# Will this change to a Trainium2 kernel pass its check?

The kernel runs 4 model parts in a row (falcon, t5enc, olmo, t5dec) on the 8 cores of one Trainium2 chip. It is written with Tile and Bass and kept as a source tree under src/, which a build step joins into one file. The check builds it, runs it in the instruction-level simulator with the race detector on, and compares the outputs with a reference. The source before the change passes.

## The change

~~~diff
--- a/src/common/planner.py
+++ b/src/common/planner.py
@@ -116,8 +116,8 @@
             prev = self.op(f"{name}.{step}", ways, [prev or after, *deps], prio, opens=opens)
             first = first or prev
         return first, prev
-    def load(self, name, mbytes, loads, deps=(), prio=0, pace=None, lag=2.3, parts=False, after=None):
-        how = lambda: dict(after=after()) if after else {}
+    def load(self, name, mbytes, loads, deps=(), prio=0, pace=None, lag=2.3, parts=False, after=None, depth=None):
+        how = lambda: {**(dict(after=after()) if after else {}), **(dict(depth=depth) if depth else {})}
         emit = lambda: (self.stream.load_parts if parts else self.stream.load)(loads, **how())
         return self.op(name, {"sp": (load_us(mbytes), emit)}, deps, prio, lag=lag, pace=pace)
     def send(self, name, emit, deps, prio, lag):
--- a/src/common/stream.py
+++ b/src/common/stream.py
@@ -1,3 +1,5 @@
+from collections import Counter, deque
+from concourse import mybir
 from src.common.config import P
 from src.common.order import behind, see
 class Load:
@@ -13,24 +15,27 @@
     return vector.rearrange("(o c) -> o c", o=1)
 def on_all(vector):
     return vector.unsqueeze(0).broadcast_to((P, *vector.shape))
-def _one_run(src):
-    *outer, (step, size) = [tuple(dim) for dim in src.ap][1:]
-    for outer_step, outer_size in reversed(outer):
-        if outer_step != step * size:
-            return False
-        size *= outer_size
-    return True
+def pieces(out, src):
+    size = P * mybir.dt.size(out.dtype)
+    for n in out.shape[1:]:
+        size *= n
+    if out.shape[0] < P or size < 3 << 17:
+        return size, [(out, src)]
+    n = 2 if size < 3 << 18 else 4
+    starts = {2: (0, 64), 4: (0, 64, 32, 96)}[n]
+    return size // n, [(out[at : at + P // n], src[at : at + P // n]) for at in starts]
 class Stream:
-    RING, SIDE, DESC = 16, 4, 1024
+    RING, SIDE = 16, 4
+    FLIGHT = 1 << 20
     def __init__(self, tc):
         self.tc, self.nc = tc, tc.nc
         sems = lambda name, count: [tc.alloc_semaphore(f"{name}{n}") for n in range(count)]
         self.ring, self.side = sems("ring", self.RING), sems("side", self.SIDE)
         self.turn = {id(self.ring): 0, id(self.side): 0}
-    def load(self, loads, *, depth=RING, desc=DESC, gate=(), after=None):
+    def load(self, loads, *, depth=RING, flight=FLIGHT, gate=(), after=None):
         if gate:
             see(self.nc.sync, gate)
-        section = self._section(loads, self.nc.sync, self.ring, depth, desc)
+        section = self._section(loads, self.nc.sync, self.ring, depth, flight)
         if after is not None:
             behind(self.tc, section, after, "leave the DMA engines to what comes first")
         return section
@@ -40,26 +45,30 @@
             last = self.nc.sync.dma_start(out=out, in_=src)
         return last
     def aside(self, loads, queue):
-        return self._section(loads, queue, self.side, self.SIDE, self.DESC)
+        return self._section(loads, queue, self.side, self.SIDE, self.FLIGHT)
     def soft(self, out, in_):
         return self.nc.gpsimd.dma_start(out=out, in_=in_)
-    def _section(self, loads, queue, ring, depth, desc):
+    def _section(self, loads, queue, ring, depth, flight):
         first = self.turn[id(ring)]
         self.turn[id(ring)] = (first + len(loads)) % depth
-        turns = [(ring[(first + n) % depth], one) for n, one in enumerate(loads)]
-        ends = [one.ends() for one in loads]
-        count, done = {}, {}
-        for sem, one in turns:
-            count[sem.name] = count.get(sem.name, 0) + 16
+        sems = [ring[(first + n) % depth] for n in range(len(loads))]
+        work = [pieces(*one.ends()) for one in loads]
+        count, done = Counter(), {}
+        for sem, one, (_, parts) in zip(sems, loads, work):
+            count[sem.name] += 16 * len(parts)
             done[sem, count[sem.name]] = [one.tile]
         count.clear()
+        flying = deque()
         with self.tc.tile_critical(done=done, name="stream"):
             section = self.tc.active_crit_inst
-            for n, ((sem, _), (out, src)) in enumerate(zip(turns, ends)):
-                if count.get(sem.name):
+            for sem, (size, parts) in zip(sems, work):
+                if count[sem.name]:
                     queue.wait_ge(sem, count[sem.name])
-                how = dict(max_dma_last_dim=desc) if _one_run(src) else {}
-                queue.dma_start(out=out, in_=src, **how).then_inc(sem, 16)
-                count[sem.name] = count.get(sem.name, 0) + 16
+                for out, src in parts:
+                    while flying and sum(one[0] for one in flying) + size > flight:
+                        queue.wait_ge(*flying.popleft()[1:])
+                    queue.dma_start(out=out, in_=src).then_inc(sem, 16)
+                    count[sem.name] += 16
+                    flying.append((size, sem, count[sem.name]))
         return section
 
--- a/src/falcon/mlp.py
+++ b/src/falcon/mlp.py
@@ -8,7 +8,8 @@
 from src.falcon.start import column
 def _plan_parts(k, key, shape, src, name, deps, prio, pace):
     loads = k.filled_parts(f"{name}_", 4, shape, lambda part: lambda: by_blocks(src(part)), key)
-    ops = [k.load(f"{name}.{part}", 0.5, [one], deps, prio=prio, pace=pace) for part, one in enumerate(loads)]
+    how = dict(prio=prio, pace=pace, depth=2)
+    ops = [k.load(f"{name}.{part}", 0.5, [one], deps, **how) for part, one in enumerate(loads)]
     return [one.tile for one in loads], ops
 def plan_load_w_up(k, q, deps, prio, pace=None):
     def rows(i):
--- a/src/olmo/config.py
+++ b/src/olmo/config.py
@@ -10,7 +10,6 @@
 SM_SCALE = 0.088388348
 YC = CW // 2
 YW = YC + 2
-LOAD_DEPTH = 4
 def input_shard_spec():
     cols = (None, ALL8)
     return {
--- a/src/olmo/plan.py
+++ b/src/olmo/plan.py
@@ -1,7 +1,7 @@
 from src.common.arena import X_AT, Plan
 from src.common.config import CW, D, KB, KD, P, block
 from src.common.stream import Load, by_blocks, one_row
-from src.olmo.config import E, F, LOAD_DEPTH
+from src.olmo.config import E, F
 SBUF = dict(
     xT=0,
     w_q0=32, w_q1=36, w_k0=40, w_k1=44, w_v0=48, w_v1=52, ang4=56, comb=57,
@@ -40,7 +40,7 @@
         for h in range(2):
             loads.append(s.filled(f"{m}{h}", [P, 8, CW], src[h]))
             s.w |= {(m, 8 * h + k): loads[-1].tile[:, k, :] for k in range(8)}
-    s.stream.load(loads, depth=LOAD_DEPTH)
+    s.stream.load(loads)
 def wo_load(s):
     wo = s.filled("wo", [P, KD, CW], s.ins["w_o"].rearrange("(h e) n -> e h n", e=E))
     s.wo = wo.tile
@@ -56,11 +56,9 @@
             for r in range(lo, hi):
                 s.wgu[j, r], s.wgu_tile[j, r] = t[:, r - lo, :, :], t
     return loads
-def down_loads(s):
+def down_loads(s, qs):
     src = by_blocks(s.ins["w_down"])
-    loads = [s.filled(f"wd{q}", [P, 2, D], src[:, block(q, 2), :]) for q in range(4)]
-    s.wd = [one.tile for one in loads]
+    loads = [s.filled(f"wd{q}", [P, 2, D], src[:, block(q, 2), :]) for q in qs]
+    s.wd += [one.tile for one in loads]
     return loads
-def load_behind(s, gate, loads):
-    s.stream.load(loads, depth=LOAD_DEPTH, gate=[gate])
 
--- a/src/olmo/stages.py
+++ b/src/olmo/stages.py
@@ -10,7 +10,7 @@
 from src.olmo.ffn import down, down_late_last, finish_hidden, gate_up, gate_up_open
 from src.olmo.final import add_partials, fold, norm_and_add, rows_to_all, rows_to_rank0, square_rows
 from src.olmo.oproj import o_project, own_rows, own_sums, x_part, y_norm, y_part
-from src.olmo.plan import down_loads, first_loads, gate_up_loads, load_behind, plan, wo_load
+from src.olmo.plan import down_loads, first_loads, gate_up_loads, plan, wo_load
 from src.olmo.qkv import project, rope_tables, rotate, send_statistics, sum_squares, transpose_x
 from src.olmo.spreads import gain_rows, make_constants, make_late_constants, spread_angles, spread_gains
 class Decoder(Layer):
@@ -29,7 +29,7 @@
     s.v = [s.tile(f"v{i}", [P, CW]) for i in range(NT)]
     s.sm = [s.tile(f"sm{i}", [P, 8], F32) for i in range(NT)]
     s.sc, s.pr, s.pn, s.pts, s.x2ps, s.yn, s.gu, s.fs, s.gu_fresh = {}, {}, {}, {}, {}, {}, {}, {}, set()
-    s.wgu, s.wgu_tile = {}, {}
+    s.wgu, s.wgu_tile, s.wd = {}, {}, []
     s.qr = [s.tile(f"qr{i}", [P, CW], F32) for i in range(NT)]
     s.kr = [s.tile(f"kr{i}", [P, CW], F32) for i in range(NT)]
 def open_block(s):
@@ -53,6 +53,7 @@
     transpose_x(s, 1)
     v = s.vps = [s.bank("v", [P, CW], n=i) for i in range(NT)]
     load()
+    s.stream.load(wo_load(s))
     project(s, q[0], "w_q", 0, range(8, KD))
     sum_squares(s, q[0], 0, 0)
     for i in range(NT):
@@ -82,7 +83,7 @@
     act, dve = s.nc.scalar.copy, s.nc.vector.tensor_copy
     fill("statistics")
     qk_scales(s)
-    load_behind(s, s.ssq_all[:], wo_load(s) + gate_up_loads(s, (0, 1)))
+    s.stream.load(gate_up_loads(s, (0, 1)), gate=[s.ssq_all[:]])
     kh = [scale_keys(s, i, s.kr[i]) for i in range(NT)]
     qh = [scale_queries(s, i, s.qr[i]) for i in range(NT)]
     open_scores(s, 0)
@@ -118,7 +119,7 @@
     mt = mix_heads(s, 1)
     send_mix(s, 1, mt)
     make_late_constants(s)
-def output_projection(s, fill):
+def output_projection(s, fill, stores):
     s.ys = []
     fill("attended")
     x_part(s, 0)
@@ -130,7 +131,9 @@
             s.keep_warm(3, 6)
     fill("y")
     x_part(s, 1)
-    load_behind(s, s.y_all[0][:], gate_up_loads(s, (1, 2, 3, 4, 5, 6, 8)) + down_loads(s))
+    s.stream.load(gate_up_loads(s, (1, 2, 3, 4, 5, 6, 8)) + down_loads(s, range(2)), gate=[s.y_all[0][:]])
+    stores()
+    s.stream.load(down_loads(s, range(2, 4)))
     s.plan.leave(0)
     open_sum = s.x2ps[1, 0][:].rearrange("p a b -> p (a b)")
     keep_warm(s.nc, 1, open_sum, s.const.zeros, start=False, stop=False, skip_group_check=True)
--- a/src/schedule.py
+++ b/src/schedule.py
@@ -14,9 +14,8 @@
     ("olmo", olmo.early),
     ("t5enc", t5enc.rows),
     ("olmo", olmo.queries_keys_values, ("t5dec", t5dec.early_weight)),
-    ("t5enc", t5enc.stores),
     ("olmo", olmo.attention, ("t5dec", t5dec.fill)),
-    ("olmo", olmo.output_projection, ("t5dec", t5dec.fill)),
+    ("olmo", olmo.output_projection, ("t5dec", t5dec.fill), ("t5enc", t5enc.stores)),
     ("t5dec", t5dec.early),
     ("olmo", olmo.hidden),
     ("olmo", olmo.down_and_rows, ("t5dec", t5dec.fill), ("t5dec", t5dec.share)),
--- a/src/t5dec/config.py
+++ b/src/t5dec/config.py
@@ -18,9 +18,9 @@
         "w_gate": cols, "w_up": cols, "w_down": cols, "mem": ("hbm", None), "g_c": (ALL8,), "g_m": (ALL8,),
     }
 UNITS_EARLY = {
-    "statistics": "T0 T1 T2", "attended": "T3", "mix": "K0 *2", "y": "K1", "norm": "v0", "rows": "w0 K2",
+    "statistics": "T0 T1 T2", "attended": "T3", "mix": "K0 *2", "y": "K1", "norm": "", "rows": "K2 K3",
 }
-UNITS_B = "K3 X0 V1 V2 G0 V3 K4"
+UNITS_B = "V0 X0 V1 V2 G0 V3 K4"
 UNITS_C = ("K5", "K6 K7 V4 V5")
 UNITS_X = ("v6 w6", "v7 w7", "", "")
 WARM_K, WARM_S, WARM_V = 1, 5, 2
--- a/src/t5dec/plan.py
+++ b/src/t5dec/plan.py
@@ -33,9 +33,10 @@
 def source_loads(st):
     return [one for n in range(4) for one in mem(st, n)]
 def first_loads(st):
-    return square(st, "wcv") + row(st, "g_a", D) + square(st, "wq") + square(st, "wk") + square(st, "wv")
+    return row(st, "g_a", D) + square(st, "wq") + square(st, "wk") + square(st, "wv")
 def next_loads(st):
-    return row(st, "g_c", CW) + row(st, "g_m", CW) + square(st, "wo") + square(st, "wcq") + ffn(st, 0)
+    gains = row(st, "g_c", CW) + row(st, "g_m", CW)
+    return square(st, "wcv") + gains + square(st, "wo") + square(st, "wcq") + ffn(st, 0)
 def ffn(st, n):
     slots = lambda src: by_rows(st.ins[src])[:, 4 * n : 4 * n + 4, :]
     return [st.filled(f"{name}{n}", [P, 4, FL], slots(src)) for name, src in (("wg", "w_gate"), ("wu", "w_up"))]
--- a/src/t5dec/stages.py
+++ b/src/t5dec/stages.py
@@ -32,16 +32,13 @@
 def fill(st, wait):
     if wait == "mix":
         st.tile("kT", [P, 2, S])
-    if wait == "norm":
-        st.tile("v", [P, RT, CW])
     units(st, UNITS_EARLY[wait], wait if wait in UNIT_BANKS else "tail")
 def early(st):
     st.stream.load(first_loads(st))
 def share(st):
     share_tiles(st, range(OWN_TILES))
 def early_rest(st):
-    theirs = [st.t[f"memT{n}"][:] for n in range(OWN_TILES, RT)]
-    st.stream.load(next_loads(st), gate=theirs)
+    st.stream.load(next_loads(st), gate=st.prog.next_x.rows)
 def open_block(st):
     names = ("mix1_all", "u1_all", "u2_all")
     st.mix1_all, st.u1_all, st.u2_all = (st.tile(name, [P, KD, T]) for name in names)
@@ -58,6 +55,7 @@
 def self_attention(st):
     [st.x] = st.prog.next_x.rows
     own_columns(st.nc.gpsimd, st.tile("xs", [P, CW])[:], st.x, st.prog.pid(st.nc.gpsimd))
+    st.tile("v", [P, RT, CW])
     gains(st, "g_a", [P, KD], "o (p k) -> o k p")
     ssq = x_squares(st)
     x_transposed(st)
~~~

## Review

The change rewrites the Stream class, drops the olmo load depth of 4, moves t5enc stores behind an olmo load and moves the t5dec value tile. The question here is how src/common/stream.py picks a semaphore, counts on it and declares done.

~~~text
$ cat -n src/common/stream.py | sed -n '1,70p'
1	from src.common.config import P
2	from src.common.order import behind, see
3	class Load:
4	    def __init__(self, tile, src, out=None):
5	        self.tile, self.src, self.out = tile, src, tile[:] if out is None else out
6	    def ends(self):
7	        return self.out, self.src() if callable(self.src) else self.src
8	def by_rows(matrix):
9	    return matrix.rearrange("(p k) c -> p k c", p=P)
10	def by_blocks(matrix):
11	    return matrix.rearrange("(k p) c -> p k c", p=P)
12	def one_row(vector):
13	    return vector.rearrange("(o c) -> o c", o=1)
14	def on_all(vector):
15	    return vector.unsqueeze(0).broadcast_to((P, *vector.shape))
16	def _one_run(src):
17	    *outer, (step, size) = [tuple(dim) for dim in src.ap][1:]
18	    for outer_step, outer_size in reversed(outer):
19	        if outer_step != step * size:
20	            return False
21	        size *= outer_size
22	    return True
23	class Stream:
24	    RING, SIDE, DESC = 16, 4, 1024
25	    def __init__(self, tc):
26	        self.tc, self.nc = tc, tc.nc
27	        sems = lambda name, count: [tc.alloc_semaphore(f"{name}{n}") for n in range(count)]
28	        self.ring, self.side = sems("ring", self.RING), sems("side", self.SIDE)
29	        self.turn = {id(self.ring): 0, id(self.side): 0}
30	    def load(self, loads, *, depth=RING, desc=DESC, gate=(), after=None):
31	        if gate:
32	            see(self.nc.sync, gate)
33	        section = self._section(loads, self.nc.sync, self.ring, depth, desc)
34	        if after is not None:
35	            behind(self.tc, section, after, "leave the DMA engines to what comes first")
36	        return section
37	    def load_parts(self, loads):
38	        for one in loads:
39	            out, src = one.ends()
40	            last = self.nc.sync.dma_start(out=out, in_=src)
41	        return last
42	    def aside(self, loads, queue):
43	        return self._section(loads, queue, self.side, self.SIDE, self.DESC)
44	    def soft(self, out, in_):
45	        return self.nc.gpsimd.dma_start(out=out, in_=in_)
46	    def _section(self, loads, queue, ring, depth, desc):
47	        first = self.turn[id(ring)]
48	        self.turn[id(ring)] = (first + len(loads)) % depth
49	        turns = [(ring[(first + n) % depth], one) for n, one in enumerate(loads)]
50	        ends = [one.ends() for one in loads]
51	        count, done = {}, {}
52	        for sem, one in turns:
53	            count[sem.name] = count.get(sem.name, 0) + 16
54	            done[sem, count[sem.name]] = [one.tile]
55	        count.clear()
56	        with self.tc.tile_critical(done=done, name="stream"):
57	            section = self.tc.active_crit_inst
58	            for n, ((sem, _), (out, src)) in enumerate(zip(turns, ends)):
59	                if count.get(sem.name):
60	                    queue.wait_ge(sem, count[sem.name])
61	                how = dict(max_dma_last_dim=desc) if _one_run(src) else {}
62	                queue.dma_start(out=out, in_=src, **how).then_inc(sem, 16)
63	                count[sem.name] = count.get(sem.name, 0) + 16
64	        return section
~~~

Lines 46 to 64 show that the old section counts each ring semaphore from zero and waits for the previous transfer on it. The hazards are a partial-count wait on a shared semaphore, and tile bytes of moved loads. The question here is which docs lines explain waits on several transfers that share one semaphore.

~~~text
$ grep -rnE 'done=|tile_critical|semaphore race|more than one (DMA|transfer)|in flight|same semaphore' docs
(library or docs, not printed)
~~~

The matches pointed to docs/trainium-docs/engines/05-dma-engines.md line 152 on shared semaphores. The question here is what that page says of intermediate values on a semaphore that two transfers in flight share.

~~~text
$ cat -n docs/trainium-docs/engines/05-dma-engines.md | sed -n '138,170p'
(library or docs, not printed)
~~~

Lines 147 to 152 of the DMA page say that a wait for an intermediate multiple of 16 can pass before the earlier transfer has landed when two in flight share a semaphore. The question here is whether library kernels wait for an intermediate count while later transfers on the same semaphore fly.

~~~text
$ grep -rnE 'wait_ge\(.*(16 \*|\* 16|DMA_INC|filled|stage_sem)' lib/concourse
(library or docs, not printed)
~~~

The grep pointed to lib/concourse/kernels/custom_comms/ring_reducescatter.py lines 363 and 378, where a wait may be for an intermediate count. The question here is whether later transfers on that semaphore are in flight at that wait.

~~~text
$ cat -n lib/concourse/kernels/custom_comms/ring_reducescatter.py | sed -n '345,418p'
(library or docs, not printed)
~~~

Lines 375 to 378 of ring_reducescatter.py wait for the earlier write before the next, because the vector engine's wait to reuse a slot would otherwise count mixed pieces of several unfinished writes, so the flight wait stays open as a race. The question here is what src/olmo/stages.py does around lines 20 to 99 in the load order.

~~~text
$ cat -n src/olmo/stages.py | sed -n '20,99p'
20	    first_loads(s)
21	    make_constants(s)
22	    s.const.make("identf", "causal", "onesf")
23	def start(s):
24	    s.x, s.xown = s.prog.next_x.rows, s.prog.next_x.own
25	    s.nc.scalar.preload_act_table_set("natural_log_exp_and_others")
26	    s.xT = s.tile("xT", [P, KD, T])
27	    s.stat, s.rsc = s.tile("stat", [P, 4], F32), s.tile("rsc", [P, 4], F32)
28	    s.qT, s.kT = s.tile("qT", [P, H, T]), s.tile("kT", [P, H, T])
29	    s.v = [s.tile(f"v{i}", [P, CW]) for i in range(NT)]
30	    s.sm = [s.tile(f"sm{i}", [P, 8], F32) for i in range(NT)]
31	    s.sc, s.pr, s.pn, s.pts, s.x2ps, s.yn, s.gu, s.fs, s.gu_fresh = {}, {}, {}, {}, {}, {}, {}, {}, set()
32	    s.wgu, s.wgu_tile = {}, {}
33	    s.qr = [s.tile(f"qr{i}", [P, CW], F32) for i in range(NT)]
34	    s.kr = [s.tile(f"kr{i}", [P, CW], F32) for i in range(NT)]
35	def open_block(s):
36	    s.ex.settle_all()
37	    s.mix_all = [s.tile(f"mix_all{i}", [P, N_CORES, H, P]) for i in range(NT)]
38	    s.y_all = [s.tile(f"y_all{i}", [P, N_CORES, YW], F32) for i in range(NT)]
39	    s.y_own = [s.tile(f"y_own{i}", [P, YW], F32) for i in range(NT)]
40	    s.part_all0 = s.tile("part_all0", [P, N_CORES, CW])
41	    s.part_all1 = [s.tile(f"part_all1_{n}", [P, 512], key="part_all1", plus=n * KB) for n in range(4)]
42	    s.ex.open(16, [*s.mix_all, *s.y_all, *s.y_own, s.part_all0, *s.part_all1])
43	def queries_keys_values(s, load):
44	    start(s)
45	    s.ssq_all = s.tile("ssq_all", [4 * N_CORES, P], F32)
46	    s.ex.land(s.ssq_all)
47	    transpose_x(s, 0)
48	    q = [s.bank("q", [P, CW], n=0)]
49	    project(s, q[0], "w_q", 0, range(0, 8))
50	    spread_angles(s)
51	    spread_gains(s)
52	    gain_rows(s)
53	    transpose_x(s, 1)
54	    v = s.vps = [s.bank("v", [P, CW], n=i) for i in range(NT)]
55	    load()
56	    project(s, q[0], "w_q", 0, range(8, KD))
57	    sum_squares(s, q[0], 0, 0)
58	    for i in range(NT):
59	        rope_tables(s, i, "q", s.gq)
60	        rope_tables(s, i, "k", s.gk)
61	    rotate(s, q[0], "q", 0, s.qr[0])
62	    q.append(s.bank("q", [P, CW], n=1))
63	    project(s, q[1], "w_q", 1)
64	    sum_squares(s, q[1], 1, 0)
65	    rotate(s, q[1], "q", 1, s.qr[1])
66	    k = [s.bank("k", [P, CW], n=i) for i in range(NT)]
67	    project(s, k[0], "w_k", 0)
68	    sum_squares(s, k[0], 0, 1)
69	    rotate(s, k[0], "k", 0, s.kr[0])
70	    project(s, k[1], "w_k", 1)
71	    sum_squares(s, k[1], 1, 1)
72	    rotate(s, k[1], "k", 1, s.kr[1])
73	    project(s, v[0], "w_v", 0, range(0, 4))
74	    send_statistics(s)
75	    open_block(s)
76	    project(s, v[0], "w_v", 0, range(4, KD))
77	    s.nc.scalar.copy(s.v[0][:], v[0][:])
78	def send_mix(s, i, mt):
79	    flat = lambda t, dims: t[:].rearrange(f"p {dims}h t -> p {dims}(h t)")
80	    s.ex.exchange(f"mix{i}", flat(s.mix_all[i], "r "), flat(mt, ""), BY_SENDER)
81	def attention(s, fill):
82	    act, dve = s.nc.scalar.copy, s.nc.vector.tensor_copy
83	    fill("statistics")
84	    qk_scales(s)
85	    load_behind(s, s.ssq_all[:], wo_load(s) + gate_up_loads(s, (0, 1)))
86	    kh = [scale_keys(s, i, s.kr[i]) for i in range(NT)]
87	    qh = [scale_queries(s, i, s.qr[i]) for i in range(NT)]
88	    open_scores(s, 0)
89	    project(s, s.vps[1], "w_v", 1, range(0, 5))
90	    for i in range(NT):
91	        heads_T(s, "keys", kh[i], s.kT, i, dve)
92	        heads_T(s, "queries", qh[i], s.qT, i, act)
93	    scores(s, 0)
94	    open_scores(s, 1)
95	    scores(s, 1)
96	    row_max(s, 0, 0)
97	    row_max(s, 0, 1)
98	    exponentials(s, 0, 0)
99	    exponentials(s, 0, 1)
~~~

The moved wo load of olmo needs its bytes free. The question here is what src/olmo/plan.py gives as addresses.

~~~text
$ cat -n src/olmo/plan.py | sed -n '1,66p'
1	from src.common.arena import X_AT, Plan
2	from src.common.config import CW, D, KB, KD, P, block
3	from src.common.stream import Load, by_blocks, one_row
4	from src.olmo.config import E, F, LOAD_DEPTH
5	SBUF = dict(
6	    xT=0,
7	    w_q0=32, w_q1=36, w_k0=40, w_k1=44, w_v0=48, w_v1=52, ang4=56, comb=57,
8	    prob0=32, prob1=33, qh0=35, kh0=35.5, qh1=36, kh1=36.5, wo=56,
9	    x2T=32, hT=40, part=44, yn0=44, yn1=48, late=56,
10	    w_gate=64, w_up=96,
11	    **{f"{name}{i}": 88 + 4 * i + n for i in range(2) for n, name in enumerate(("ca_q", "sa_q", "ca_k", "sa_k"))},
12	    rot_a=120, rot_b=121, qr0=122, qr1=123, kr0=124, kr1=125,
13	    mix_all1=132, part_all0=136,
14	    wd0=0, wd1=140, wd2=148, wd3=156,
15	)
16	LANDING = dict(y_all0=4160, y_all1=4160, y_own0=544, y_own1=544, ssq_all=512, part_all1=4 * KB)
17	BANKS = dict(
18	    xt=(4, 5, 6, 7), q=(0, 2), k=(1, 3), v=(4, 5), ang=3, gb=(1, 2), gm=7, st=6,
19	    tot=6, keys=(0, 4), queries=(1, 7), sc=((2, 3), (6, 0)), pt=((4, 1), (4, 5)), mx=((2, 3), (6, 7)),
20	    x2=((0, 1, 2, 3), (4, 5, 6, 7)), y=(4, 5), gu=range(8),
21	    dn=(((0,), (1,), (2,), (3,)), ((5,), (6,), (7, 2), (5, 3))),
22	    oss=(6, 0), ft=(7, 2), fo=(5, 1),
23	)
24	def plan():
25	    fixed, at = {name: int(at * KB) for name, at in SBUF.items()}, 180 * KB
26	    fixed["mix_all0"] = X_AT["t5dec"]
27	    for name, size in LANDING.items():
28	        fixed[name], at = at, at + size
29	    return Plan(fixed, [(16 * KB, 20 * KB), (at, 204 * KB + 896), (20 * KB, 31 * KB)], BANKS)
30	def first_loads(s):
31	    ins = s.ins
32	    s.grow, s.gm8, s.ang4 = s.tile("grow", [1, 3, CW]), s.tile("gm8", [8, CW]), s.tile("ang4", [64, 2, 4, 64])
33	    loads = [Load(s.grow, one_row(ins[m]), s.grow[:, j, :]) for j, m in enumerate(("g_qn", "g_kn", "g_a2"))]
34	    loads.append(Load(s.gm8, ins["g_m2"].rearrange("(b c) -> b c", b=8)))
35	    angles = lambda m: ins[m].rearrange("(a b) e -> a b e", b=4)
36	    loads += [Load(s.ang4, angles(m), s.ang4[:, j, :, :]) for j, m in enumerate(("cos", "sin"))]
37	    s.w = {}
38	    for m in ("w_q", "w_k", "w_v"):
39	        src = ins[m].rearrange("(h p k) n -> h p k n", p=P, k=8)
40	        for h in range(2):
41	            loads.append(s.filled(f"{m}{h}", [P, 8, CW], src[h]))
42	            s.w |= {(m, 8 * h + k): loads[-1].tile[:, k, :] for k in range(8)}
43	    s.stream.load(loads, depth=LOAD_DEPTH)
44	def wo_load(s):
45	    wo = s.filled("wo", [P, KD, CW], s.ins["w_o"].rearrange("(h e) n -> e h n", e=E))
46	    s.wo = wo.tile
47	    return [wo]
48	def gate_up_loads(s, cuts):
49	    loads = []
50	    views = [s.ins[m].rearrange("(r p i) n -> p r i n", p=P, i=2) for m in ("w_gate", "w_up")]
51	    for lo, hi in zip(cuts, cuts[1:]):
52	        for j, key in enumerate(("w_gate", "w_up")):
53	            name, src = f"w{'gu'[j]}{lo}", views[j][:, lo:hi, :, :]
54	            loads.append(s.filled(name, [P, hi - lo, 2, F], src, key=key, plus=lo * 4 * F))
55	            t = loads[-1].tile
56	            for r in range(lo, hi):
57	                s.wgu[j, r], s.wgu_tile[j, r] = t[:, r - lo, :, :], t
58	    return loads
59	def down_loads(s):
60	    src = by_blocks(s.ins["w_down"])
61	    loads = [s.filled(f"wd{q}", [P, 2, D], src[:, block(q, 2), :]) for q in range(4)]
62	    s.wd = [one.tile for one in loads]
63	    return loads
64	def load_behind(s, gate, loads):
65	    s.stream.load(loads, depth=LOAD_DEPTH, gate=[gate])
~~~

Plan line 8 puts wo at 56 and line 45 gives it KD by CW per partition, where line 7 has ang4 at 56 and comb at 57. The question here is where src/olmo reads ang4 and comb, before or after the moved wo load.

~~~text
$ grep -rnE 'ang4|comb\b|"late"|def rope_tables|def spread_angles|s\.rows_at|"comb"' src/olmo
src/olmo/stages.py:158:    s.late = s.tile("late", [P, 4, CW], F32)
src/olmo/plan.py:7:    w_q0=32, w_q1=36, w_k0=40, w_k1=44, w_v0=48, w_v1=52, ang4=56, comb=57,
src/olmo/plan.py:32:    s.grow, s.gm8, s.ang4 = s.tile("grow", [1, 3, CW]), s.tile("gm8", [8, CW]), s.tile("ang4", [64, 2, 4, 64])
src/olmo/plan.py:36:    loads += [Load(s.ang4, angles(m), s.ang4[:, j, :, :]) for j, m in enumerate(("cos", "sin"))]
src/olmo/spreads.py:6:    s.comb = s.tile("comb", [64, 260])
src/olmo/spreads.py:7:    zero_one(s.nc, s.comb[:], [([[-1, 260]], 3, 4)])
src/olmo/spreads.py:19:def spread_angles(s):
src/olmo/spreads.py:24:        pairs = ((s.comb[:, off(b) : off(b) + P], s.ang4[:, :, b, :]) for b in range(4))
src/olmo/qkv.py:5:def rope_tables(s, i, nm, g):
~~~

The matches in src/olmo show comb made and filled at lines 6 and 7 of src/olmo/spreads.py, and comb and ang4 read at line 24, in spread_angles; stages line 50 calls it ahead of the moved wo load, so that read comes first. The flight waits weigh most, and the detector's own rule was not printed. The question here is whether the check reports the intermediate counts.

## Verdict

1. The change cuts loads of at least 3 << 17 bytes over all P partitions into two or four pieces, which all increment one semaphore, and limits a section to 1 << 20 bytes in flight.
2. Before, line 60 of src/common/stream.py waited for the full count of the semaphore's earlier transfer before the next one on it, so one transfer was in flight per semaphore.
3. Now, when the limit is met, SP can wait for the oldest piece's count, 16, while the other pieces of the same load are in flight on the same semaphore. src/olmo/plan.py has six such loads in one section: P x 8 x CW in bfloat16, 4 KB per partition, 512 KB, two pieces of 256 KB. Four pieces fill the limit, and the fifth waits for 16 on a semaphore that carries 32.
4. Docs line 152 says such a wait can pass on the later transfer's increments; ring_reducescatter.py lines 375 to 378 order writes for that reason. The detector's body was not seen, so the report of a semaphore race is likely, not proven.
5. Bytes: the wo load follows spread_angles, the reader of ang4 and comb. This is closed.

Forecast: semaphore race.

## The check

~~~text
tile_stack_falcon_t5_olmo_t5dec_b.py: 50 modules, 3273 lines
E   concourse.bass_interp.WorkerRaceCondition: Worker process crashed during simulation: 5 (exit code 1), 6 (exit code 1), 7 (exit code 1), 8 (exit code 1)
E   Worker 5 raised bass_rust.SemaphoreRace: SP (I-14056) waits for semaphore $111 ring10 >= 32, which can be met by SP (I-14051) (incremented it to 32) and also by SP (I-14054) (incremented it to 80): on hardware the wait may pass after either.
E   (The other workers' errors are in this exception's `raised`, and on stderr.)
1 failed
~~~

## Finding the cause

The run raised SemaphoreRace on workers 5 to 8: SP's wait I-14056 for ring10 at 32 can be met by I-14051, which made it 32, and I-14054, which made it 80. The question here is whether check.log names the source lines or the other workers' semaphores.

~~~text
$ grep -rnE 'Semaphore|ring[0-9]+|I-140[45][0-9]|src/|Worker [0-9]' check.log
20:Worker 7 failed:
33:bass_rust.SemaphoreRace: SP (I-14056) waits for semaphore $111 ring10 >= 32, which can be met by SP (I-14051) (incremented it to 32) and also by SP (I-14054) (incremented it to 80): on hardware the wait may pass after either.
34:Worker 8 failed:
47:bass_rust.SemaphoreRace: SP (I-14056) waits for semaphore $111 ring10 >= 32, which can be met by SP (I-14051) (incremented it to 32) and also by SP (I-14054) (incremented it to 80): on hardware the wait may pass after either.
48:Worker 6 failed:
61:bass_rust.SemaphoreRace: SP (I-14056) waits for semaphore $111 ring10 >= 32, which can be met by SP (I-14051) (incremented it to 32) and also by SP (I-14054) (incremented it to 80): on hardware the wait may pass after either.
62:Worker 5 failed:
75:bass_rust.SemaphoreRace: SP (I-14056) waits for semaphore $111 ring10 >= 32, which can be met by SP (I-14051) (incremented it to 32) and also by SP (I-14054) (incremented it to 80): on hardware the wait may pass after either.
90:E   Worker 5 raised bass_rust.SemaphoreRace: SP (I-14056) waits for semaphore $111 ring10 >= 32, which can be met by SP (I-14051) (incremented it to 32) and also by SP (I-14054) (incremented it to 80): on hardware the wait may pass after either.
~~~

check.log repeats the same wait and the same two increments on workers 5 to 8, and its matched lines name no source line. The question here is which lines of the changed src/common/stream.py make the count 32 for one piece and 80 for another, and emit the wait.

~~~text
$ cat -n src/common/stream.py | sed -n '16,74p'
16	def on_all(vector):
17	    return vector.unsqueeze(0).broadcast_to((P, *vector.shape))
18	def pieces(out, src):
19	    size = P * mybir.dt.size(out.dtype)
20	    for n in out.shape[1:]:
21	        size *= n
22	    if out.shape[0] < P or size < 3 << 17:
23	        return size, [(out, src)]
24	    n = 2 if size < 3 << 18 else 4
25	    starts = {2: (0, 64), 4: (0, 64, 32, 96)}[n]
26	    return size // n, [(out[at : at + P // n], src[at : at + P // n]) for at in starts]
27	class Stream:
28	    RING, SIDE = 16, 4
29	    FLIGHT = 1 << 20
30	    def __init__(self, tc):
31	        self.tc, self.nc = tc, tc.nc
32	        sems = lambda name, count: [tc.alloc_semaphore(f"{name}{n}") for n in range(count)]
33	        self.ring, self.side = sems("ring", self.RING), sems("side", self.SIDE)
34	        self.turn = {id(self.ring): 0, id(self.side): 0}
35	    def load(self, loads, *, depth=RING, flight=FLIGHT, gate=(), after=None):
36	        if gate:
37	            see(self.nc.sync, gate)
38	        section = self._section(loads, self.nc.sync, self.ring, depth, flight)
39	        if after is not None:
40	            behind(self.tc, section, after, "leave the DMA engines to what comes first")
41	        return section
42	    def load_parts(self, loads):
43	        for one in loads:
44	            out, src = one.ends()
45	            last = self.nc.sync.dma_start(out=out, in_=src)
46	        return last
47	    def aside(self, loads, queue):
48	        return self._section(loads, queue, self.side, self.SIDE, self.FLIGHT)
49	    def soft(self, out, in_):
50	        return self.nc.gpsimd.dma_start(out=out, in_=in_)
51	    def _section(self, loads, queue, ring, depth, flight):
52	        first = self.turn[id(ring)]
53	        self.turn[id(ring)] = (first + len(loads)) % depth
54	        sems = [ring[(first + n) % depth] for n in range(len(loads))]
55	        work = [pieces(*one.ends()) for one in loads]
56	        count, done = Counter(), {}
57	        for sem, one, (_, parts) in zip(sems, loads, work):
58	            count[sem.name] += 16 * len(parts)
59	            done[sem, count[sem.name]] = [one.tile]
60	        count.clear()
61	        flying = deque()
62	        with self.tc.tile_critical(done=done, name="stream"):
63	            section = self.tc.active_crit_inst
64	            for sem, (size, parts) in zip(sems, work):
65	                if count[sem.name]:
66	                    queue.wait_ge(sem, count[sem.name])
67	                for out, src in parts:
68	                    while flying and sum(one[0] for one in flying) + size > flight:
69	                        queue.wait_ge(*flying.popleft()[1:])
70	                    queue.dma_start(out=out, in_=src).then_inc(sem, 16)
71	                    count[sem.name] += 16
72	                    flying.append((size, sem, count[sem.name]))
73	        return section
~~~

If each piece takes its own semaphore, the depth that falcon passes counts pieces instead of loads. The question here is what shapes and types the falcon loads with depth 2 have, and so how many pieces each makes.

~~~text
$ cat -n src/falcon/mlp.py | sed -n '1,40p'
1	from concourse import bass
2	from src.common.config import ACTF, KB, KD, P, block
3	from src.common.pe import project_T
4	from src.common.planner import Later, mm_us
5	from src.common.routes import xor_index
6	from src.common.stream import by_blocks
7	from src.falcon.config import DC, KF
8	from src.falcon.start import column
9	def _plan_parts(k, key, shape, src, name, deps, prio, pace):
10	    loads = k.filled_parts(f"{name}_", 4, shape, lambda part: lambda: by_blocks(src(part)), key)
11	    how = dict(prio=prio, pace=pace, depth=2)
12	    ops = [k.load(f"{name}.{part}", 0.5, [one], deps, **how) for part, one in enumerate(loads)]
13	    return [one.tile for one in loads], ops
14	def plan_load_w_up(k, q, deps, prio, pace=None):
15	    def rows(i):
16	        row = xor_index(k.prog.pid(k.nc.sync) % 4, i) * DC
17	        return k.ins["w_up"][bass.ds(row, DC), q * 512 : (q + 1) * 512]
18	    k.w_up[q], k.ready_up[q] = _plan_parts(k, f"w_up{q}", [P, 4, 512], rows, f"w_up{q}", deps, prio, pace)
19	def plan_load_w_down(k, i, deps, prio, pace=None):
20	    def columns(part):
21	        column = xor_index(k.prog.pid(k.nc.sync) % 4, i) * DC
22	        return k.ins["w_down"][part * 4 * P : (part + 1) * 4 * P, bass.ds(column, DC)]
23	    key = ("w_up1", "w_down1", "w_down2", "w_up0")[i]
24	    k.w_down[i], k.ready_down[i] = _plan_parts(k, key, [P, 4, DC], columns, f"w_down{i}", deps, prio, pace)
25	def plan_up(k, s, arrived, after):
26	    nc, tag = k.nc, f"up{s}"
27	    over = {} if s == 0 else dict(key="h2", plus=(s - 1) * 4 * KB)
28	    hid = k.tile(f"hid{s}", [P, KF, P], **over)
29	    k.hid[s], k.hid_ready[s], k.up_read[s] = hid, [], []
30	    for q in range(4):
31	        acc, steps = Later(lambda: k.tagged("acc", (P, 4, P), name="up")), []
32	        for f in range(4):
33	            def pe(q=q, f=f, acc=acc):
34	                weight = lambda d, f: k.w_up[q][d // 4][:, d % 4, block(f)]
35	                project_T(nc, lambda f: acc.opened()[:, f, :], weight, lambda d: k.h2[s][:, d // 4, d % 4, :], [f])
36	            steps.append((f"{q}.{f}", mm_us(P, KD), pe, [*arrived, *k.ready_up[q]]))
37	        first, prev = k.chain(tag, tag, "acc", steps, 40 + s)
38	        k.up_read[s].append(prev)
39	        def act(q=q, acc=acc):
40	            for f in range(4):
~~~

Lines 67 to 72 of src/common/stream.py put all pieces of a load on one semaphore, and line 69 waits for the oldest piece's count alone. The falcon loads are P x 4 x 512 at line 18 of src/falcon/mlp.py, likely bfloat16, two pieces each. The question here is whether one semaphore per piece clears the report.

The message names SP's wait I-14056 for ring10 >= 32. I-14051 makes it 32 and I-14054 makes it 80. In the changed src/common/stream.py, pieces cuts a load over all P partitions of at least 3 << 18 bytes into four transfers, and lines 67 to 72 put all four on one semaphore. From 16 at entry the counts are 32, 48, 64 and 80. When the next piece would pass 1 << 20 bytes in flight, line 69 waits for the oldest piece alone, 32, while the three later ones can still add to ring10. Increments of a later piece can thus meet the wait before the first has landed. The old code waited for the whole count before it put another transfer on a semaphore.

~~~diff
--- a/src/common/stream.py
+++ b/src/common/stream.py
@@ -49,26 +49,27 @@
     def soft(self, out, in_):
         return self.nc.gpsimd.dma_start(out=out, in_=in_)
     def _section(self, loads, queue, ring, depth, flight):
+        cut = [(one.tile, *pieces(*one.ends())) for one in loads]
+        work = [(tile, size, *part) for tile, size, parts in cut for part in parts]
         first = self.turn[id(ring)]
-        self.turn[id(ring)] = (first + len(loads)) % depth
-        sems = [ring[(first + n) % depth] for n in range(len(loads))]
-        work = [pieces(*one.ends()) for one in loads]
+        self.turn[id(ring)] = (first + len(work)) % depth
+        sems = [ring[(first + n) % depth] for n in range(len(work))]
         count, done = Counter(), {}
-        for sem, one, (_, parts) in zip(sems, loads, work):
-            count[sem.name] += 16 * len(parts)
-            done[sem, count[sem.name]] = [one.tile]
+        for sem, (tile, *_) in zip(sems, work):
+            count[sem.name] += 16
+            done[sem, count[sem.name]] = [tile]
         count.clear()
         flying = deque()
         with self.tc.tile_critical(done=done, name="stream"):
             section = self.tc.active_crit_inst
-            for sem, (size, parts) in zip(sems, work):
+            for sem, (_, size, out, src) in zip(sems, work):
                 if count[sem.name]:
                     queue.wait_ge(sem, count[sem.name])
-                for out, src in parts:
-                    while flying and sum(one[0] for one in flying) + size > flight:
-                        queue.wait_ge(*flying.popleft()[1:])
-                    queue.dma_start(out=out, in_=src).then_inc(sem, 16)
-                    count[sem.name] += 16
-                    flying.append((size, sem, count[sem.name]))
+                    flying = deque(one for one in flying if one[1] is not sem)
+                while flying and sum(one[0] for one in flying) + size > flight:
+                    queue.wait_ge(*flying.popleft()[1:])
+                queue.dma_start(out=out, in_=src).then_inc(sem, 16)
+                count[sem.name] += 16
+                flying.append((size, sem, count[sem.name]))
         return section
 
--- a/src/falcon/mlp.py
+++ b/src/falcon/mlp.py
@@ -8,7 +8,7 @@
 from src.falcon.start import column
 def _plan_parts(k, key, shape, src, name, deps, prio, pace):
     loads = k.filled_parts(f"{name}_", 4, shape, lambda part: lambda: by_blocks(src(part)), key)
-    how = dict(prio=prio, pace=pace, depth=2)
+    how = dict(prio=prio, pace=pace, depth=4)
     ops = [k.load(f"{name}.{part}", 0.5, [one], deps, **how) for part, one in enumerate(loads)]
     return [one.tile for one in loads], ops
 def plan_load_w_up(k, q, deps, prio, pace=None):
~~~

The report on the ring semaphores likely goes away, since each semaphore then carries one transfer at a time and every wait names the full count so far. The limit in flight and the pieces stay. A second fault could still show later, likely at the moved t5enc stores, whose slots were not followed to the end.

~~~text
tile_stack_falcon_t5_olmo_t5dec_b.py: 50 modules, 3274 lines
Relative error of output 0 in the simulator: 4.741e-03
Relative error of output 1 in the simulator: 6.352e-03
Relative error of output 2 in the simulator: 7.200e-03
Relative error of output 3 in the simulator: 8.164e-03
1 passed
~~~

The fix was run again with one part left out at a time (lines of the changed kernel):
- src/common/stream.py:52: needed; without it: E   NameError: name 'work' is not defined
- src/common/stream.py:53: needed; without it: E   ValueError: not enough values to unpack (expected 4, got 2)
- src/common/stream.py:57: needed; without it: E   ValueError: too many values to unpack (expected 2)
- src/common/stream.py:64: needed; without it: E   ValueError: too many values to unpack (expected 2)
- src/common/stream.py:67: needed; without it: E   NameError: name 'parts' is not defined
- src/falcon/mlp.py:11: not needed, the check passes without it.

What is left of the fix, which passes:

~~~diff
--- a/src/common/stream.py
+++ b/src/common/stream.py
@@ -49,26 +49,27 @@
     def soft(self, out, in_):
         return self.nc.gpsimd.dma_start(out=out, in_=in_)
     def _section(self, loads, queue, ring, depth, flight):
+        cut = [(one.tile, *pieces(*one.ends())) for one in loads]
+        work = [(tile, size, *part) for tile, size, parts in cut for part in parts]
         first = self.turn[id(ring)]
-        self.turn[id(ring)] = (first + len(loads)) % depth
-        sems = [ring[(first + n) % depth] for n in range(len(loads))]
-        work = [pieces(*one.ends()) for one in loads]
+        self.turn[id(ring)] = (first + len(work)) % depth
+        sems = [ring[(first + n) % depth] for n in range(len(work))]
         count, done = Counter(), {}
-        for sem, one, (_, parts) in zip(sems, loads, work):
-            count[sem.name] += 16 * len(parts)
-            done[sem, count[sem.name]] = [one.tile]
+        for sem, (tile, *_) in zip(sems, work):
+            count[sem.name] += 16
+            done[sem, count[sem.name]] = [tile]
         count.clear()
         flying = deque()
         with self.tc.tile_critical(done=done, name="stream"):
             section = self.tc.active_crit_inst
-            for sem, (size, parts) in zip(sems, work):
+            for sem, (_, size, out, src) in zip(sems, work):
                 if count[sem.name]:
                     queue.wait_ge(sem, count[sem.name])
-                for out, src in parts:
-                    while flying and sum(one[0] for one in flying) + size > flight:
-                        queue.wait_ge(*flying.popleft()[1:])
-                    queue.dma_start(out=out, in_=src).then_inc(sem, 16)
-                    count[sem.name] += 16
-                    flying.append((size, sem, count[sem.name]))
+                    flying = deque(one for one in flying if one[1] is not sem)
+                while flying and sum(one[0] for one in flying) + size > flight:
+                    queue.wait_ge(*flying.popleft()[1:])
+                queue.dma_start(out=out, in_=src).then_inc(sem, 16)
+                count[sem.name] += 16
+                flying.append((size, sem, count[sem.name]))
         return section
 
~~~

## Why

In the changed src/common/stream.py, all pieces of one load increment the same ring semaphore, and once the next piece would exceed the limit in flight, SP waits for the oldest piece's count while later pieces of that load may still be adding. The run raised SemaphoreRace on workers 5 to 8: SP's wait for ring10 >= 32 can be met by the increment to 32 and by the one to 80. The message names no load. With one ring turn per piece, and the cut and the limit kept, the check passed, also without the falcon depth edit. Leaving out single lines in stream.py gave only Python errors, so those runs isolate nothing further. In these stream sections, waiting for a semaphore's whole count before its next transfer held, while an intermediate wait with later pieces already issued on it failed.

Read before the verdict: src/common/stream.py:1-70, docs/trainium-docs/engines/05-dma-engines.md:138-170, lib/concourse/kernels/custom_comms/ring_reducescatter.py:345-418, src/olmo/stages.py:20-99, src/olmo/plan.py:1-66.
